# Will this change to a Trainium2 kernel pass its check?

The kernel runs 3 model parts in a row (wan, longf, mobilellm) on the 8 cores of one Trainium2 chip. It is written with Tile and Bass and kept as a source tree under src/, which a build step joins into one file. The check builds it, runs it in the instruction-level simulator with the race detector on, and compares the outputs with a reference. The source before the change passes.

## The change

~~~diff
--- a/src/wan/mod.py
+++ b/src/wan/mod.py
@@ -43,6 +43,8 @@
     nc, sb, vecs = kit.nc, kit.sb, kit.bank16(6)[:, 0:93]
     s.dve.after(s.pe, s.pe.did(nc.tensor.transpose(vecs, sb["vec_rows"][:, :], sb["ident"][0:93, 0:93])))
     s.dve.did(nc.vector.tensor_copy(sb["vecs"][:], vecs))
+    s.dve.after(s.dve)
+    s.dve.did(nc.vector.tensor_scalar(out=sb["vecs"][:, 12:24], in0=sb["vecs"][:, 12:24], scalar1=1.0, scalar2=None, op0=ALU.add))
     s.finish(s.dve, sb["vecs"], kit.ps[3])
     s.finish(s.pe, sb["vec_rows"], sb["ident"])
 def first(kit, s):
@@ -60,11 +62,10 @@
     return gather(kit, [rows(kit, "mod_a")], "R p f -> S (R p) f")
 def apply_first(kit, s, psum):
     nc, sb = kit.nc, kit.sb
-    add_up(kit, s, sb["mod_a_rows"][:, 0, :], psum)
-    s.dve.after(s.pe)
-    s.dve.did(nc.vector.tensor_tensor(out=sb["mod"][:, 0:24], in0=psum, in1=sb["vecs"][:, 0:24], op=ALU.add))
-    s.dve.after(s.dve)
-    return s.dve.did(nc.vector.tensor_scalar(out=sb["mod"][:, 12:24], in0=sb["mod"][:, 12:24], scalar1=1.0, scalar2=None, op0=ALU.add))
+    nc.tensor.matmul(psum, lhsT=sb["mod_a_rows"][:, 0, :], rhs=sb["halves"][:], start=True, stop=False)
+    s.act.after(s.pe, s.pe.did(nc.tensor.matmul(psum, lhsT=sb["ident_f"][:], rhs=sb["vecs"][:, 0:24], start=False, stop=True)))
+    s.finish(s.pe, sb["vecs"])
+    return s.act.did(nc.scalar.activation(sb["mod"][:, 0:24], psum, ACT.Copy))
 def second(kit, s, cols, half):
     partial(kit, s, ["w_mod_b0", "w_mod_b1", "w_mod_b2"], 1, range(12 * half, 12 * half + 12), cols, half == 1)
 def second_out(kit, s, cols, psum):
--- a/src/wan/norm.py
+++ b/src/wan/norm.py
@@ -14,92 +14,88 @@
         s.load("load_d", kit.sb[name], half(kit.sb[name], kit.ins[f"wan_{name}"], pid % 2, 0, 4), engine)
 def tile(kit, i):
     return kit.sb[f"x_half{i // 2}"][:, i % 2, :]
+class Measure:
+    def __init__(self, kit, s):
+        self.kit, self.s, self.roots = kit, s, {}
+        self.st = [kit.sb["ln_stat"][:, 21 * i:21 * i + 21] for i in range(C.TILES)]
+    def look(self, i):
+        for c in range(3):
+            stats(self.s, tile(self.kit, i), self.st[i], c, 3)
+        self.seen = moments(self.s, self.st[i], 3)
+        return self.seen
+    def root(self, i, seen):
+        self.s.act.after(self.s.dve, seen)
+        self.roots[i] = rsqrt(self.s, self.st[i][:, 20:21], self.st[i][:, 19:20], "eps6")
+    def divide(self, i):
+        self.s.dve.after(self.s.act, self.roots[i])
+        normalize(self.s, tile(self.kit, i), tile(self.kit, i), self.st[i][:, 18:19], self.st[i][:, 20:21])
+    def divide_by_act(self, i):
+        nc, (act, dve), mean, rstd = self.kit.nc, (self.s.act, self.s.dve), self.st[i][:, 18:19], self.st[i][:, 20:21]
+        dve.after(act, self.roots[i])
+        act.after(dve, dve.did(nc.vector.tensor_scalar(out=mean, in0=mean, scalar1=rstd, scalar2=-1.0, op0=ALU.mult, op1=ALU.mult)))
+        act.did(nc.scalar.activation(tile(self.kit, i), tile(self.kit, i), ACT.Identity, scale=rstd, bias=mean))
 def measure(kit):
     nc, sb = kit.nc, kit.sb
     with mod.spread_first(kit):
         with section(kit, "wan modulation a, norm") as s:
-            act, dve = s.act, s.dve
-            st = [sb["ln_stat"][:, 21 * i:21 * i + 21] for i in range(C.TILES)]
-            ends = {}
-            def look(i, other=None):
-                for c in range(3):
-                    stats(s, tile(kit, i), st[i], c, 3)
-                    if c == 0 and other is not None:
-                        mean, rstd = st[other][:, 18:19], st[other][:, 20:21]
-                        dve.after(act, ends[other])
-                        act.after(dve, dve.did(nc.vector.tensor_scalar(out=mean, in0=mean, scalar1=rstd, scalar2=-1.0, op0=ALU.mult, op1=ALU.mult)))
-                        act.did(nc.scalar.activation(tile(kit, other), tile(kit, other), ACT.Identity, scale=rstd, bias=mean))
-                moments(s, st[i], 3)
-                act.after(dve)
-                rsqrt(s, st[i][:, 20:21], st[i][:, 19:20], "eps6")
-                ends[i] = act.n
-            def divide(i):
-                dve.after(act, ends[i])
-                normalize(s, tile(kit, i), tile(kit, i), st[i][:, 18:19], st[i][:, 20:21])
+            x = Measure(kit, s)
             mod.condition(kit, s)
             nc.scalar.preload_act_table_set(EXP_SET)
             warm(kit, s, 2, 8)
-            look(0)
-            look(1, 0)
+            x.root(0, x.look(0))
+            seen = x.look(1)
+            x.divide_by_act(0)
+            x.root(1, seen)
             mod.vectors(kit, s)
             mod.first(kit, s)
-            s.sp.after(dve)
+            s.sp.after(s.dve)
             s.prefetch(2)
             load_rope(kit, s, nc.sync, kit.pid_sp)
             s.load("load_b", sb["mem"], [(sb["mem"][:], kit.ins["wan_mem"][:, :])])
             consts.load_pick(kit, s, nc.sync, kit.pid_sp)
-            look(2, 1)
-            s.finish(act, sb["x_half0"])
-            look(3)
-            divide(2)
-            divide(3)
-            s.finish(dve, sb["x_half1"])
-            s.finish(act, sb["ln_stat"], sb["eps6"])
+            x.divide_by_act(1)
+            s.finish(s.dve, sb["ln_stat"])
+            s.finish(s.act, sb["x_half0"], sb["ln_stat"], sb["eps6"])
             s.finish(s.pe, sb["heat"], kit.ps[1])
 class Turned:
     def __init__(self, kit, s):
-        self.kit, self.s, self.turned, self.emptied = kit, s, {}, {}
+        self.kit, self.s, self.turned, self.emptied, self.free = kit, s, {}, {}, {}
     def begin(self):
         kit, s = self.kit, self.s
-        warm(kit, s, 4, 14)
+        warm(kit, s, 4, 8)
         ready = mod.apply_first(kit, s, kit.bank(7)[:, 0:24])
-        s.act.after(s.dve, ready)
-        s.dve.after(s.dve, ready)
-        s.refill(s.dve, ready, "w_cq1")
+        self.free[7] = (s.act, ready)
+        s.refill(s.act, ready, "w_cq1")
+        return ready
+    def bank(self, b, k):
+        return 4 + k % 4 if b else k % 8
     def psum(self, b, k):
-        return self.kit.bank16(4 * b + k % 4)[:, 0:256]
+        return self.kit.bank16(self.bank(b, k))[:, 0:256]
     def turn(self, b, k):
         kit, pe = self.kit, self.s.pe
-        if k >= 4:
-            pe.after(*self.emptied[b, k - 4])
+        if self.bank(b, k) in self.free:
+            pe.after(*self.free[self.bank(b, k)])
         for a in range(2):
             last = kit.nc.tensor.transpose(self.psum(b, k)[:, a * 128:(a + 1) * 128], tile(kit, 2 * b + a)[:, k * 128:(k + 1) * 128], kit.sb["ident"][:])
         self.turned[b, k] = pe.did(last)
-    def modulate(self, b, k):
-        nc, sb, line, p = self.kit.nc, self.kit.sb, self.s.act if (k % 5 in (0, 2) if b else k < 8) else self.s.dve, self.psum(b, k)
+    def modulate(self, b, k, line):
+        nc, sb, p = self.kit.nc, self.kit.sb, self.psum(b, k)
         scale, shift, out = sb["mod"][:, 12 + k:13 + k], sb["mod"][:, k:k + 1], sb[f"h_t{b}"][:, k, :]
         line.after(self.s.pe, self.turned[b, k])
         if line is self.s.dve:
             n = line.did(nc.vector.tensor_scalar(out=out, in0=p, scalar1=scale, scalar2=shift, op0=ALU.mult, op1=ALU.add))
         else:
             n = line.did(nc.scalar.activation(out, p, ACT.Identity, scale=scale, bias=shift))
-        self.emptied[b, k] = (line, n)
-        self.s.touch(line, 4 * b + k % 4)
-    def run(self, b, ahead, step):
-        for k in range(C.KT + ahead):
-            if k < C.KT:
-                self.turn(b, k)
-                step()
-            if k >= ahead:
-                self.modulate(b, k - ahead)
+        self.emptied[b, k] = self.free[self.bank(b, k)] = (line, n)
+        self.s.touch(line, self.bank(b, k))
     def wait(self, b):
         for line in (self.s.act, self.s.dve):
             self.s.pe.after(line, max(n for (tiles, _), (by, n) in self.emptied.items() if tiles == b and by is line))
     def finish(self):
         s, sb = self.s, self.kit.sb
-        s.finish(s.pe, sb["x_half0"], sb["x_half1"], sb["ident"], sb["halves"], sb["mod_a_rows"], sb["heat"])
-        s.finish(s.dve, sb["mod"], sb["vecs"], sb["h_t0"], sb["h_t1"])
-        s.finish(s.act, sb["h_t0"], sb["h_t1"])
+        s.finish(s.pe, sb["x_half0"], sb["x_half1"], sb["ident"], sb["ident_f"], sb["halves"], sb["mod_a_rows"], sb["heat"])
+        s.finish(s.dve, sb["mod"], sb["h_t0"], sb["h_t1"], sb["x_half1"], sb["ln_stat"])
+        s.finish(s.act, sb["mod"], sb["h_t0"], sb["h_t1"], sb["ln_stat"], sb["eps6"])
 def rope_tables(kit, s):
     nc, sb = kit.nc, kit.sb
     for a in range(2):
--- a/src/wan/qkv.py
+++ b/src/wan/qkv.py
@@ -5,6 +5,7 @@
 from src.wan import config as C, memkv, mod, norm
 from src.wan.bias import bias_row
 QUERIES, KEYS = 0, 1
+BY_ACT = 7
 def project(kit, s, name, i, psum, step=lambda k: None):
     w = [s.weights(f"w_{name}{j}") for j in range(2)] if i == 0 else [kit.stream.get(f"w_{name}{j}") for j in range(2)]
     if name != "v":
@@ -53,13 +54,28 @@
     s.finish(s.dve, sb["raw"], sb["rope_a"], sb["rope_b"], sb["rot"], sb[gain], sb["cos2"], sb["sin2"])
 def queries(kit):
     with section(kit, "wan queries") as s:
-        tiles, at, left = norm.Turned(kit, s), [kit.bank(i)[:, 0:C.G] for i in range(C.TILES)], iter(range(C.KT))
+        tiles, x, at, left = norm.Turned(kit, s), norm.Measure(kit, s), [kit.bank(i)[:, 0:C.G] for i in range(C.TILES)], iter(range(C.KT))
+        act, dve = s.act, s.dve
         def turn(k):
             if k % 2 == 0 and (j := next(left, None)) is not None:
                 tiles.turn(1, j)
-                tiles.modulate(1, j)
-        tiles.begin()
-        tiles.run(0, 3, lambda: None)
+                tiles.modulate(1, j, act if j % 5 in (0, 2) else dve)
+        seen = [x.look(i) for i in (2, 3)]
+        ready = tiles.begin()
+        for k in range(8):
+            tiles.turn(0, k)
+        for k in range(BY_ACT):
+            tiles.modulate(0, k, act)
+            if k in (2, 4):
+                x.root(1 + k // 2, seen[k // 2 - 1])
+        for k in range(8, C.KT):
+            tiles.turn(0, k)
+        dve.after(act, ready)
+        for k in range(BY_ACT, C.KT):
+            tiles.modulate(0, k, dve)
+        for i in (2, 3):
+            x.divide(i)
+        s.pe.after(dve)
         for _ in range(2):
             turn(0)
         tiles.wait(0)
~~~

## Review

The diff moves the LayerNorm of tiles 2 and 3 from the section in norm.py's measure into queries, and replaces add_up in apply_first by two matmuls. This look reads src/wan/norm.py before the change, to see what the hunks leave in place: stats, moments, rsqrt and section imports. Which files define those helpers?

~~~text
$ cat -n src/wan/norm.py | sed -n '1,80p'
1	from src.common import consts
2	from src.common.base import ACT, ALU, EXP_SET
3	from src.common.lines import section
4	from src.common.norms import moments, normalize, rsqrt, stats
5	from src.common.warm import warm
6	from src.wan import config as C, mod
7	from src.wan.tokens import half
8	def load(kit, s, piece, *queues):
9	    x = kit.sb[f"x_half{piece}"]
10	    for i, (engine, pid) in enumerate(queues):
11	        s.load(f"load_x{piece}", x, half(x, kit.ins["wan_x"], pid % 2, 2 * piece, 2)[i::len(queues)], engine)
12	def load_rope(kit, s, engine, pid):
13	    for name in ("cos", "sin"):
14	        s.load("load_d", kit.sb[name], half(kit.sb[name], kit.ins[f"wan_{name}"], pid % 2, 0, 4), engine)
15	def tile(kit, i):
16	    return kit.sb[f"x_half{i // 2}"][:, i % 2, :]
17	def measure(kit):
18	    nc, sb = kit.nc, kit.sb
19	    with mod.spread_first(kit):
20	        with section(kit, "wan modulation a, norm") as s:
21	            act, dve = s.act, s.dve
22	            st = [sb["ln_stat"][:, 21 * i:21 * i + 21] for i in range(C.TILES)]
23	            ends = {}
24	            def look(i, other=None):
25	                for c in range(3):
26	                    stats(s, tile(kit, i), st[i], c, 3)
27	                    if c == 0 and other is not None:
28	                        mean, rstd = st[other][:, 18:19], st[other][:, 20:21]
29	                        dve.after(act, ends[other])
30	                        act.after(dve, dve.did(nc.vector.tensor_scalar(out=mean, in0=mean, scalar1=rstd, scalar2=-1.0, op0=ALU.mult, op1=ALU.mult)))
31	                        act.did(nc.scalar.activation(tile(kit, other), tile(kit, other), ACT.Identity, scale=rstd, bias=mean))
32	                moments(s, st[i], 3)
33	                act.after(dve)
34	                rsqrt(s, st[i][:, 20:21], st[i][:, 19:20], "eps6")
35	                ends[i] = act.n
36	            def divide(i):
37	                dve.after(act, ends[i])
38	                normalize(s, tile(kit, i), tile(kit, i), st[i][:, 18:19], st[i][:, 20:21])
39	            mod.condition(kit, s)
40	            nc.scalar.preload_act_table_set(EXP_SET)
41	            warm(kit, s, 2, 8)
42	            look(0)
43	            look(1, 0)
44	            mod.vectors(kit, s)
45	            mod.first(kit, s)
46	            s.sp.after(dve)
47	            s.prefetch(2)
48	            load_rope(kit, s, nc.sync, kit.pid_sp)
49	            s.load("load_b", sb["mem"], [(sb["mem"][:], kit.ins["wan_mem"][:, :])])
50	            consts.load_pick(kit, s, nc.sync, kit.pid_sp)
51	            look(2, 1)
52	            s.finish(act, sb["x_half0"])
53	            look(3)
54	            divide(2)
55	            divide(3)
56	            s.finish(dve, sb["x_half1"])
57	            s.finish(act, sb["ln_stat"], sb["eps6"])
58	            s.finish(s.pe, sb["heat"], kit.ps[1])
59	class Turned:
60	    def __init__(self, kit, s):
61	        self.kit, self.s, self.turned, self.emptied = kit, s, {}, {}
62	    def begin(self):
63	        kit, s = self.kit, self.s
64	        warm(kit, s, 4, 14)
65	        ready = mod.apply_first(kit, s, kit.bank(7)[:, 0:24])
66	        s.act.after(s.dve, ready)
67	        s.dve.after(s.dve, ready)
68	        s.refill(s.dve, ready, "w_cq1")
69	    def psum(self, b, k):
70	        return self.kit.bank16(4 * b + k % 4)[:, 0:256]
71	    def turn(self, b, k):
72	        kit, pe = self.kit, self.s.pe
73	        if k >= 4:
74	            pe.after(*self.emptied[b, k - 4])
75	        for a in range(2):
76	            last = kit.nc.tensor.transpose(self.psum(b, k)[:, a * 128:(a + 1) * 128], tile(kit, 2 * b + a)[:, k * 128:(k + 1) * 128], kit.sb["ident"][:])
77	        self.turned[b, k] = pe.did(last)
78	    def modulate(self, b, k):
79	        nc, sb, line, p = self.kit.nc, self.kit.sb, self.s.act if (k % 5 in (0, 2) if b else k < 8) else self.s.dve, self.psum(b, k)
80	        scale, shift, out = sb["mod"][:, 12 + k:13 + k], sb["mod"][:, k:k + 1], sb[f"h_t{b}"][:, k, :]
~~~

Lines 3 and 4 of norm.py answer it: section comes from src/common/lines.py, and moments, rsqrt and stats come from src/common/norms.py. Hazards so far: x.divide and x.look in queries use counts of s.act and s.dve, so waits rest on after, did and finish. What do after, did, finish, refill and touch do in src/common/lines.py?

~~~text
$ cat -n src/common/lines.py | sed -n '1,80p'
1	from contextlib import contextmanager
2	class Line:
3	    def __init__(self, engine, sem):
4	        self.engine, self.sem, self.n = engine, sem, 0
5	    def did(self, inst, by=1):
6	        inst.then_inc(self.sem, by)
7	        self.n += by
8	        return self.n
9	    def after(self, line, n=None):
10	        self.engine.wait_ge(line.sem, line.n if n is None else n)
11	class Section:
12	    def __init__(self, kit):
13	        nc, sem = kit.nc, kit.sems
14	        self.kit, self.done, self.loaded, self.read, self.groups, self.touched, self.recent = kit, {}, {}, {}, {}, {}, []
15	        self.pe, self.dve, self.act = Line(nc.tensor, sem["pe"]), Line(nc.vector, sem["dve"]), Line(nc.scalar, sem["act"])
16	        self.pool, self.sp = Line(nc.gpsimd, sem["pool"]), Line(nc.sync, sem["sp"])
17	    def finish(self, line, *tensors, n=None):
18	        self.done.setdefault((line.sem, line.n if n is None else n), []).extend(t[:] for t in tensors)
19	    def claim(self, line, *tensors):
20	        line.engine.clobber_nop([line.engine.lower_ap(t[:]) for t in tensors])
21	    def touch(self, line, *banks):
22	        for bank in banks:
23	            self.touched[line.sem, bank // 2] = line.n
24	    def load(self, group, tensor, parts, engine=None, reads=()):
25	        engine = engine or self.kit.nc.sync
26	        sem = self.kit.sems[group]
27	        entry = self.groups.setdefault(group, [sem, 0, []])
28	        for dst, src in parts:
29	            engine.dma_start(out=dst, in_=src).then_inc(sem, 16)
30	            entry[1] += 16
31	        entry[2] += [tensor, *reads]
32	    def weights(self, name, line=None):
33	        stream = self.kit.stream
34	        slot = stream.slot(name)
35	        if slot in self.loaded:
36	            (line or self.pe).engine.wait_ge(stream.sems[slot], self.loaded[slot])
37	        return stream.get(name)
38	    def drop(self, name, line=None, n=None, hold=False):
39	        stream, line = self.kit.stream, line or self.pe
40	        self.read[stream.slot(name)] = (line, line.n if n is None else n)
41	        stream.release(name)
42	        if not hold:
43	            self.refill()
44	    def release(self, name):
45	        self.kit.stream.release(name)
46	    def refill(self, line=None, n=None, upto=None, pace=None):
47	        stream = self.kit.stream
48	        if line:
49	            self.sp.after(line, n)
50	        while (slot := stream.free(upto)) is not None:
51	            if slot in self.read:
52	                self.sp.after(*self.read[slot])
53	            if pace and len(self.recent) >= pace:
54	                self.sp.engine.wait_ge(*self.recent[-pace])
55	            self.loaded[slot] = stream.issue(self.loaded.get(slot, 0))
56	            self.recent.append((stream.sems[slot], self.loaded[slot]))
57	    def prefetch(self, count, engine=None):
58	        stream = self.kit.stream
59	        for _ in range(count):
60	            slot = stream.free(None)
61	            self.loaded[slot] = stream.issue(engine=engine)
62	    def keep(self, *names, line=None):
63	        stream, line = self.kit.stream, line or self.pe
64	        for name in names:
65	            self.read[stream.slot(name)] = (line, line.n)
66	    def close(self):
67	        stream = self.kit.stream
68	        for slot, (line, n) in self.read.items():
69	            if slot not in self.loaded:
70	                self.finish(line, stream.slots[slot], n=n)
71	        for (sem, pair), n in self.touched.items():
72	            self.done.setdefault((sem, n), []).append(self.kit.ps[pair][:])
73	        for line in (self.pe, self.dve, self.act, self.pool, self.sp):
74	            if line.n:
75	                self.done.setdefault((line.sem, line.n), [])
76	        for sem, n, tensors in self.groups.values():
77	            self.done.setdefault((sem, n), []).extend(t[:] for t in tensors)
78	        for slot, n in self.loaded.items():
79	            self.done.setdefault((stream.sems[slot], n), []).append(stream.slots[slot][:])
80	@contextmanager
~~~

lines.py shows it: after is wait_ge on line.n or a given count, did adds 1 by default, refill with a line makes SP wait, finish records tensors in done under a (semaphore, count) pair, and close adds further entries to done. Hazards named: stats to moments order on DVE, rsqrt by ACT or DVE, and unreleased ln_stat. Which engine and count do moments, rsqrt, stats and normalize, imported in norm.py line 4, use?

~~~text
$ cat -n src/common/norms.py | sed -n '1,50p'
1	from src.common.base import ACT, ALU
2	def rsqrt(s, out, x, eps, scale=1.0):
3	    act = s.act
4	    act.did(act.engine.activation(out, x, ACT.Ln, bias=s.kit.sb[eps][0:x.shape[0], :], scale=scale))
5	    act.after(act)
6	    return act.did(act.engine.activation(out, out, ACT.Exp, scale=-0.5))
7	def rsqrt_once(s, out, x, eps, scale=1.0):
8	    return s.act.did(s.act.engine.activation(out, x, ACT.Abs_reciprocal_sqrt, bias=s.kit.sb[eps][0:x.shape[0], :], scale=scale))
9	def stats(s, x, st, c, chunks):
10	    n = x.shape[1] // chunks
11	    return s.dve.did(s.dve.engine.bn_stats(out=st[:, 6 * c:6 * c + 6], in_=x[:, c * n:(c + 1) * n]))
12	def moments(s, st, chunks):
13	    s.dve.after(s.dve)
14	    end = 6 * chunks
15	    return s.dve.did(s.dve.engine.bn_aggr(out=st[:, end:end + 2], in_=st[:, 0:end].rearrange("p (c s) -> p c s", s=6)))
16	def normalize(s, out, x, mean, rstd):
17	    return s.dve.did(s.dve.engine.tensor_scalar(out=out, in0=x, scalar1=mean, scalar2=rstd, op0=ALU.subtract, op1=ALU.mult))
~~~

The kernel's section function starts at lines.py line 80 and has not been printed. The hazard is what happens at a section's end: which engines wait, whether counts clear, and whether tensors named by no finish call are handed on. What does section do from line 80 of src/common/lines.py?

~~~text
$ cat -n src/common/lines.py | sed -n '80,120p'
80	@contextmanager
81	def section(kit, name):
82	    s = Section(kit)
83	    with kit.tc.tile_critical(name=name, done=s.done):
84	        yield s
85	        s.close()
~~~

norms.py lines 2-17 show stats, moments and normalize on DVE and rsqrt as two ACT operations with a self-wait; lines.py 80-85 hand s.done to tile_critical. The diff's mod.py hunks move the plus one into vectors and sum in PSUM. How do add_up, vectors, first and spread_first read and write vecs, mod and halves before the change?

~~~text
$ cat -n src/wan/mod.py | sed -n '1,80p'
1	from src.common.base import ACT, ALU, BF
2	from src.common.exchange import gather
3	from src.common.lines import section
4	from src.wan import config as C
5	def load_cond(kit, s, engine):
6	    s.load("load_l", kit.sb["cond_row"], [(kit.sb["cond_row"][:], kit.ins["wan_cond"][:, :])], engine)
7	def load_vectors(kit, s, engine):
8	    sb, ins = kit.sb, kit.ins
9	    rows, blocks = sb["vec_rows"], lambda x: x.rearrange("(a b) -> a b", b=128)
10	    s.load("load_a", rows, [
11	        (rows[0:72, :], blocks(ins["wan_b_mod"][:])), (rows[72:89, :], blocks(ins["wan_b_up"][0:2176])),
12	        (rows[89:90, :], blocks(ins["wan_b_up"][2112:2240])), (rows[90:93, :], blocks(ins["wan_b_v"][:])),
13	    ], engine)
14	def partial(kit, s, names, per, blocks, psum, last_of_all=True):
15	    views = [s.weights(n) for n in names]
16	    for b in blocks:
17	        for k in range(3):
18	            w = views[k // per][:, k % per, b * 128:b * 128 + 128]
19	            last = kit.nc.tensor.matmul(psum[:, b:b + 1], lhsT=w, rhs=kit.sb["cond"][:, k:k + 1], start=k == 0, stop=k == 2)
20	    s.pe.did(last)
21	    for n in names if last_of_all else ():
22	        s.drop(n, hold=True)
23	def rows_out(kit, s, cols, psum, rows, psum_out):
24	    nc, parts = kit.nc, rows.shape[1]
25	    s.dve.after(s.pe)
26	    s.dve.did(nc.vector.tensor_copy(cols, psum))
27	    s.pe.after(s.dve)
28	    for i in range(parts):
29	        last = nc.tensor.transpose(psum_out[:, 128 * i:128 * i + 128], cols[:, 12 * i:12 * i + 12], kit.sb["ident_f"][:])
30	    s.dve.after(s.pe, s.pe.did(last))
31	    s.dve.did(nc.vector.tensor_copy(rows, psum_out.rearrange("p (a f) -> p a f", a=parts)))
32	def add_up(kit, s, rows, psum):
33	    return s.pe.did(kit.nc.tensor.matmul(psum, lhsT=rows, rhs=kit.sb["halves"][:], start=True, stop=True))
34	def condition(kit, s):
35	    nc, sb, (pe, act), cond = kit.nc, kit.sb, (s.pe, s.act), kit.bank(7)[:, 0:3]
36	    for k in range(3):
37	        last = nc.tensor.matmul(cond[:, k:k + 1], lhsT=sb["cond_row"][0:1, k * 128:k * 128 + 128], rhs=sb["ones_sq"][0:1, 0:1], start=True, stop=True)
38	    act.after(pe, pe.did(last))
39	    act.did(nc.scalar.activation(sb["cond"][:], cond, ACT.Silu))
40	    s.finish(act, kit.ps[3])
41	    s.finish(pe, sb["cond_row"], sb["ones_sq"])
42	def vectors(kit, s):
43	    nc, sb, vecs = kit.nc, kit.sb, kit.bank16(6)[:, 0:93]
44	    s.dve.after(s.pe, s.pe.did(nc.tensor.transpose(vecs, sb["vec_rows"][:, :], sb["ident"][0:93, 0:93])))
45	    s.dve.did(nc.vector.tensor_copy(sb["vecs"][:], vecs))
46	    s.finish(s.dve, sb["vecs"], kit.ps[3])
47	    s.finish(s.pe, sb["vec_rows"], sb["ident"])
48	def first(kit, s):
49	    sb = kit.sb
50	    cols, rows = kit.bank(5)[:, 0:12], kit.bank(4)[0:12, 0:128]
51	    s.pe.after(s.act, 1)
52	    partial(kit, s, ["w_mod_a0", "w_mod_a1"], 2, range(12), cols)
53	    rows_out(kit, s, sb["mod_a"][:], cols, sb["mod_a_row"][:], rows)
54	    s.finish(s.dve, sb["mod_a"], sb["mod_a_row"], kit.ps[2])
55	    s.finish(s.pe, sb["cond"], sb["ident_f"])
56	def rows(kit, name):
57	    flat = lambda x: x[:].rearrange("p a f -> p (a f)")
58	    return flat(kit.sb[f"{name}_rows"]), flat(kit.sb[f"{name}_row"])
59	def spread_first(kit):
60	    return gather(kit, [rows(kit, "mod_a")], "R p f -> S (R p) f")
61	def apply_first(kit, s, psum):
62	    nc, sb = kit.nc, kit.sb
63	    add_up(kit, s, sb["mod_a_rows"][:, 0, :], psum)
64	    s.dve.after(s.pe)
65	    s.dve.did(nc.vector.tensor_tensor(out=sb["mod"][:, 0:24], in0=psum, in1=sb["vecs"][:, 0:24], op=ALU.add))
66	    s.dve.after(s.dve)
67	    return s.dve.did(nc.vector.tensor_scalar(out=sb["mod"][:, 12:24], in0=sb["mod"][:, 12:24], scalar1=1.0, scalar2=None, op0=ALU.add))
68	def second(kit, s, cols, half):
69	    partial(kit, s, ["w_mod_b0", "w_mod_b1", "w_mod_b2"], 1, range(12 * half, 12 * half + 12), cols, half == 1)
70	def second_out(kit, s, cols, psum):
71	    sb = kit.sb
72	    rows_out(kit, s, sb["mod_b"][:], cols, sb["mod_b_row"][:], psum)
73	    s.finish(s.dve, sb["mod_b"], sb["mod_b_row"], kit.ps[2], kit.ps[3])
74	    s.finish(s.pe, sb["cond"], sb["ident_f"])
75	def sums(kit, s):
76	    nc, sb, psum = kit.nc, kit.sb, kit.bank(6)[:, 0:48]
77	    for i in range(2):
78	        add_up(kit, s, sb["mod_b_rows"][:, i, :], psum[:, 24 * i:24 * i + 24])
79	    s.dve.after(s.pe)
80	    order = lambda x, names: x.rearrange(f"p ({names} b) -> p t i b", t=2, i=2)
~~~

mod.py lines 42-47 show vecs copied by DVE with finish after the copy, and lines 32-33 with the call at line 63 show add_up as one PE matmul on mod_a_rows and halves; lines 59-60 send the rows through gather, whose body was not shown. Hazards: ident_f, ln_stat, eps6 and x_half1 now serve in queries. Where are these tiles, vecs, halves and mod_a_rows placed, freed and shared?

~~~text
$ grep -rnE 'ln_stat|eps6|ident_f|"?vecs\b|halves|mod_a_rows|x_half|"mod"' src
src/landing.py:5:    ("mod_a_rows",), ("sum_rows",), ("mod_b_rows", "m_r_all"),
src/wan/norm.py:9:    x = kit.sb[f"x_half{piece}"]
src/wan/norm.py:16:    return kit.sb[f"x_half{i // 2}"][:, i % 2, :]
src/wan/norm.py:22:            st = [sb["ln_stat"][:, 21 * i:21 * i + 21] for i in range(C.TILES)]
src/wan/norm.py:34:                rsqrt(s, st[i][:, 20:21], st[i][:, 19:20], "eps6")
src/wan/norm.py:52:            s.finish(act, sb["x_half0"])
src/wan/norm.py:56:            s.finish(dve, sb["x_half1"])
src/wan/norm.py:57:            s.finish(act, sb["ln_stat"], sb["eps6"])
src/wan/norm.py:80:        scale, shift, out = sb["mod"][:, 12 + k:13 + k], sb["mod"][:, k:k + 1], sb[f"h_t{b}"][:, k, :]
src/wan/norm.py:100:        s.finish(s.pe, sb["x_half0"], sb["x_half1"], sb["ident"], sb["halves"], sb["mod_a_rows"], sb["heat"])
src/wan/norm.py:101:        s.finish(s.dve, sb["mod"], sb["vecs"], sb["h_t0"], sb["h_t1"])
src/wan/query.py:41:    scaled = rsqrt(s, total, total, "eps6", 1.0 / C.D)
src/wan/query.py:53:    s.finish(act, sb["square"], sb["eps6"])
src/wan/cross_output.py:37:            rsqrt(s, st[:, 20:21], st[:, 19:20], "eps6")
src/wan/cross_output.py:50:                scale, shift, out = sb["mod"][:, 48 + k:49 + k], sb["mod"][:, 36 + k:37 + k], sb[f"h2{k // 4}"][:, k % 4, :]
src/wan/cross_output.py:58:            s.finish(dve, sb["x2"], sb["x1"], sb["x2_h"], sb["stat"], sb["mod"])
src/wan/cross_output.py:59:            s.finish(act, sb["eps6"])
src/wan/plan.py:6:    ("vec_rows", [93, 128], BF, "w_mod", "w_ln"), ("vecs", [128, 93], F32, "w_mod", "w_up"),
src/wan/plan.py:7:    ("mod_a", [128, 12], F32, "w_mod", "w_ln"), ("mod_a_row", [12, 1, 128], F32, "w_mod", "w_q"), ("mod_a_rows", [96, 1, 128], F32, "w_mod", "w_q"),
src/wan/plan.py:10:    ("mod", [128, 72], F32, "w_mod", "w_co"),
src/wan/plan.py:17:    *((f"x_half{j}", [128, 2, D], BF, "w_mod", "w_q") for j in range(2)), ("ln_stat", [128, 84], F32, "w_mod", "w_ln"), *((f"h_t{b}", [128, KT, 256], BF, "w_q", "w_qkv") for b in range(2)),
src/wan/mod.py:29:        last = nc.tensor.transpose(psum_out[:, 128 * i:128 * i + 128], cols[:, 12 * i:12 * i + 12], kit.sb["ident_f"][:])
src/wan/mod.py:33:    return s.pe.did(kit.nc.tensor.matmul(psum, lhsT=rows, rhs=kit.sb["halves"][:], start=True, stop=True))
src/wan/mod.py:43:    nc, sb, vecs = kit.nc, kit.sb, kit.bank16(6)[:, 0:93]
src/wan/mod.py:44:    s.dve.after(s.pe, s.pe.did(nc.tensor.transpose(vecs, sb["vec_rows"][:, :], sb["ident"][0:93, 0:93])))
src/wan/mod.py:45:    s.dve.did(nc.vector.tensor_copy(sb["vecs"][:], vecs))
src/wan/mod.py:46:    s.finish(s.dve, sb["vecs"], kit.ps[3])
src/wan/mod.py:55:    s.finish(s.pe, sb["cond"], sb["ident_f"])
src/wan/mod.py:63:    add_up(kit, s, sb["mod_a_rows"][:, 0, :], psum)
src/wan/mod.py:65:    s.dve.did(nc.vector.tensor_tensor(out=sb["mod"][:, 0:24], in0=psum, in1=sb["vecs"][:, 0:24], op=ALU.add))
src/wan/mod.py:67:    return s.dve.did(nc.vector.tensor_scalar(out=sb["mod"][:, 12:24], in0=sb["mod"][:, 12:24], scalar1=1.0, scalar2=None, op0=ALU.add))
src/wan/mod.py:74:    s.finish(s.pe, sb["cond"], sb["ident_f"])
src/wan/mod.py:82:        out=order(sb["mod"][:, 24:72], "t i"), in0=order(psum, "i t"), in1=order(sb["vecs"][:, 24:72], "t i"), op=ALU.add))
src/wan/mod.py:83:    s.finish(s.pe, sb["halves"], sb["mod_b_rows"])
src/wan/mod.py:87:        last = kit.nc.tensor.transpose(kit.bank(7)[0:12, 128 * a:128 * a + 128], kit.sb["mod"][:, at:at + 12], kit.sb["ident_f"][:])
src/wan/mod.py:93:    dve.did(nc.vector.tensor_scalar(out=sb["mod"][:, 48:60], in0=sb["mod"][:, 48:60], scalar1=1.0, scalar2=None, op0=ALU.add))
src/wan/mod.py:94:    s.finish(dve, sb["mod"], sb["gate_rows"])
src/wan/mod.py:95:    s.finish(s.pe, sb["mod"], sb["ident_f"])
src/wan/up.py:46:            freed[m] = act.did(nc.scalar.activation(sb["hid"][rows, m, :], kit.bank(m % 8)[rows, 0:256], ACT.Gelu_apprx_tanh, bias=sb["vecs"][rows, 72 + m:73 + m]))
src/wan/up.py:50:        s.finish(act, sb["hid"], sb["vecs"], *kit.ps)
(86 lines in all)
~~~

The grep put vecs, mod_a_rows, mod, x_half and ln_stat in src/wan/plan.py lines 6-17; at line 17 ln_stat has the pair w_mod, w_ln while x_half has w_mod, w_q, and the diff holds no hunk there. Hazard: queries writes and reads ln_stat beyond its span. Which tiles in src/wan/plan.py begin at w_q?

~~~text
$ cat -n src/wan/plan.py | sed -n '1,60p'
1	from src.common.base import BF, F32
2	from src.wan.config import D, G, H, HALF, HEADS, HT, KT, TILES
3	STAGES = ["w_mod", "w_ln", "w_q", "w_qkv", "w_attn", "w_mix", "w_o", "w_cq", "w_cross", "w_co", "w_up", "w_down", "w_out"]
4	BUFFERS = [
5	    ("cond_row", [1, 384], BF, "w_mod", "w_ln"), ("cond", [128, 3], BF, "w_mod", "w_attn"),
6	    ("vec_rows", [93, 128], BF, "w_mod", "w_ln"), ("vecs", [128, 93], F32, "w_mod", "w_up"),
7	    ("mod_a", [128, 12], F32, "w_mod", "w_ln"), ("mod_a_row", [12, 1, 128], F32, "w_mod", "w_q"), ("mod_a_rows", [96, 1, 128], F32, "w_mod", "w_q"),
8	    ("mod_b", [128, 24], F32, "w_qkv", "w_qkv"), ("mod_b_row", [12, 2, 128], F32, "w_qkv", "w_attn"), ("mod_b_rows", [96, 2, 128], F32, "w_qkv", "w_attn"),
9	    ("gate_rows", [12, 2, 128], BF, "w_qkv", "w_attn"),
10	    ("mod", [128, 72], F32, "w_mod", "w_co"),
11	    ("mem", [128, D], BF, "w_mod", "w_qkv"), ("mem_t", [128, KT, 128], BF, "w_qkv", "w_qkv"),
12	    ("mk", [128, G], BF, "w_qkv", "w_qkv"), ("memkv", [128, 6, 128], BF, "w_qkv", "w_o"),
13	    ("memkv_all", [128, 8, 6, 128], BF, "w_qkv", "w_cross"),
14	    ("brow", [128, D], BF, "w_attn", "w_cq"), ("brow_g", [128, 768], BF, "w_mod", "w_qkv"),
15	    ("g_q", [128, G], BF, "w_mod", "w_qkv"), ("g_k", [128, G], BF, "w_mod", "w_qkv"), ("g_ck", [128, G], BF, "w_mod", "w_qkv"),
16	    ("g_cq", [128, D], BF, "w_attn", "w_cq"),
17	    *((f"x_half{j}", [128, 2, D], BF, "w_mod", "w_q") for j in range(2)), ("ln_stat", [128, 84], F32, "w_mod", "w_ln"), *((f"h_t{b}", [128, KT, 256], BF, "w_q", "w_qkv") for b in range(2)),
18	    ("cos", [128, TILES, 64], BF, "w_mod", "w_q"), ("sin", [128, TILES, 64], BF, "w_mod", "w_q"),
19	    ("cos2", [128, TILES, 64, 2], BF, "w_q", "w_qkv"), ("sin2", [128, TILES, 64, 2], BF, "w_q", "w_qkv"),
20	    ("raw", [128, 2, G], BF, "w_q", "w_qkv"), ("rope_a", [128, 2, G], BF, "w_q", "w_qkv"), ("rope_b", [128, 2, G], BF, "w_q", "w_qkv"),
21	    ("rot", [128, 2, TILES, G], BF, "w_q", "w_qkv"), ("square", [128, 512], BF, "w_q", "w_cq"),
22	    ("ssq", [128, 9], F32, "w_q", "w_qkv"), ("sum_row", [9, 128], F32, "w_qkv", "w_qkv"), ("sum_rows", [72, 128], F32, "w_qkv", "w_qkv"),
23	    ("rstd", [128, 9], F32, "w_qkv", "w_qkv"), ("stat", [128, 64], F32, "w_o", "w_co"),
24	    ("diag8", [128, 8, 128], BF, "w_qkv", "w_qkv"), ("diag4", [128, 4, 128], BF, "w_o", "w_cross"), ("diag_m", [128, 128], BF, "w_qkv", "w_qkv"),
25	    *((f"k_{o}{h}", [128, 512], BF, "w_qkv", "w_attn") for h in range(HEADS) for o in ("own", "oth")),
26	    ("v_own", [128, TILES, G], BF, "w_qkv", "w_attn"), ("v_oth", [128, TILES, G], BF, "w_qkv", "w_attn"),
27	    *((f"q_t{h}", [128, 512], BF, "w_qkv", "w_attn") for h in range(HEADS)),
28	    ("prob_wide", [128, 3, 1024], BF, "w_attn", "w_attn"), ("prob_t_wide", [128, 3, 1024], BF, "w_attn", "w_attn"),
29	    ("diag", [128, 3, 2, 128], BF, "w_attn", "m_attn"), ("att_stat", [128, 24], F32, "w_attn", "m_attn"),
30	    *((f"mix{h}", [128, 8, 64], BF, "w_attn", "w_mix") for h in range(3)), *((f"mix_all{h}", [128, 8, 64], BF, "w_attn", "w_o") for h in range(3)),
31	    ("x_own", [128, D], BF, "w_attn", "w_o"), ("gate2", [128, D], BF, "w_attn", "w_o"), ("gate5", [128, D], BF, "w_attn", "l_o"),
32	    ("x1", [128, D], F32, "w_o", "w_up"), ("b_co", [128, D], BF, "w_attn", "w_o"), ("b_down", [128, D], BF, "w_up", "w_up"), ("x1_b", [128, D], BF, "w_o", "w_o"), *((f"x1_t{c}", [128, 4, 128], BF, "w_o", "w_cq") for c in range(3)),
33	    ("q2", [128, D], BF, "w_o", "w_cq"), *((f"q2_t{c}", [128, 4, 128], BF, "w_o", "w_cross") for c in range(3)), ("cq", [128, 4], F32, "w_o", "w_cross"),
34	    ("p2", [128, H, 256], BF, "w_o", "w_cross"), ("p2_t", [128, 2 * H, 128], BF, "w_o", "w_cross"),
35	    *((f"cmix{c}", [128, 4, 128], BF, "w_o", "w_co") for c in range(3)), ("x2", [128, D], F32, "w_co", "l_o"),
36	    ("x2_h", [128, D], BF, "w_co", "w_co"), *((f"h2{o}{c}", [128, 4, 128], BF, "w_co", "w_up") for c in range(3) for o in ("", "_oth")),
37	    ("hid", [128, HT, 256], BF, "w_up", "l_o"), ("x2g", [128, 384], F32, "w_down", "l_o"),
38	    *((f"part{i}{o}", [128, HALF], BF, "w_down", "l_o") for i in range(2) for o in ("", "_oth")),
39	    *((f"y0_{h}", [128, HALF], BF, "w_down", "l_down") for h in ("lo", "hi")),
40	]
~~~

plan.py line 3 lists stages w_mod, w_ln, w_q in order; line 17 spans ln_stat from w_mod to w_ln, while cos2, sin2, raw, rope_a, rope_b, rot, square, ssq and h_t begin at w_q. The file does not show what a span does. Which lines read BUFFERS, and run queries and measure?

~~~text
$ grep -rnE 'BUFFERS|STAGES|stage\b|enter\(|\.queries|\.measure|w_ln"?\)|w_q"?\)|def place|alloc' src
src/wan/plan.py:3:STAGES = ["w_mod", "w_ln", "w_q", "w_qkv", "w_attn", "w_mix", "w_o", "w_cq", "w_cross", "w_co", "w_up", "w_down", "w_out"]
src/wan/plan.py:4:BUFFERS = [
src/wan/plan.py:5:    ("cond_row", [1, 384], BF, "w_mod", "w_ln"), ("cond", [128, 3], BF, "w_mod", "w_attn"),
src/wan/plan.py:6:    ("vec_rows", [93, 128], BF, "w_mod", "w_ln"), ("vecs", [128, 93], F32, "w_mod", "w_up"),
src/wan/plan.py:7:    ("mod_a", [128, 12], F32, "w_mod", "w_ln"), ("mod_a_row", [12, 1, 128], F32, "w_mod", "w_q"), ("mod_a_rows", [96, 1, 128], F32, "w_mod", "w_q"),
src/wan/plan.py:17:    *((f"x_half{j}", [128, 2, D], BF, "w_mod", "w_q") for j in range(2)), ("ln_stat", [128, 84], F32, "w_mod", "w_ln"), *((f"h_t{b}", [128, KT, 256], BF, "w_q", "w_qkv") for b in range(2)),
src/wan/plan.py:18:    ("cos", [128, TILES, 64], BF, "w_mod", "w_q"), ("sin", [128, TILES, 64], BF, "w_mod", "w_q"),
src/mobilellm/down.py:29:def placed(kit, r):
src/mobilellm/plan.py:3:STAGES = ["m_in", "m_qkv", "m_attn", "m_o", "m_up", "m_down", "m_out"]
src/mobilellm/plan.py:4:BUFFERS = [
src/schedule.py:16:FIRST, LAST = w_plan.STAGES[0], m_plan.STAGES[-1]
src/schedule.py:37:    norm.measure(kit)
src/schedule.py:38:    qkv.queries(kit)
src/schedule.py:91:        rows = [(*r, FIRST, LAST) for r in consts.ROWS] + w_plan.BUFFERS + l_plan.BUFFERS + m_plan.BUFFERS
src/schedule.py:92:        kit.sb = Arena(ctx, nc, rows, landing.GROUPS, w_plan.STAGES + l_plan.STAGES + m_plan.STAGES)
src/schedule.py:94:        kit.sems = {name: tc.alloc_semaphore(name) for name in ("pe", "dve", "act", "pool", "sp", *GROUPS_OF_LOADS)}
src/common/arena.py:14:def place(rows, stages, base, far):
src/common/arena.py:43:            nc.alloc_sbuf_tensor_at(f"ring{i}", [128, SLOT_BYTES // 2], BF, offset=base + i * SLOT_BYTES)
src/common/arena.py:51:                self.of[name] = nc.alloc_sbuf_tensor_at(name, list(shape), dtype, offset=base + at)
src/common/arena.py:55:            self.of[name] = nc.alloc_sbuf_tensor_at(name, list(shape), dtype, offset=base + at + offset)
src/common/stream.py:27:        self.sems = [kit.tc.alloc_semaphore(f"slot{i}") for i in range(RING_SLOTS)]
src/longf/plan.py:3:STAGES = ["l_in", "l_qkv", "l_attn", "l_o", "l_up", "l_down", "l_out"]
src/longf/plan.py:4:BUFFERS = [
src/build.py:181:    def place(name):
~~~

The grep shows schedule.py lines 37-38 running measure and then queries, and schedule.py lines 91-92 passing the plans' BUFFERS and STAGES to Arena, with allocation at fixed offsets in src/common/arena.py lines 43, 51 and 55. How does place in that file use the last stage, and can ln_stat's bytes go to a tile that begins at w_q?

~~~text
$ cat -n src/common/arena.py | sed -n '1,70p'
1	from src.common.base import BF, F32, U8, nbytes
2	ARENA_BYTES = 206 * 1024
3	RING_SLOTS, SLOT_BYTES = 20, 6144
4	PAD = 64
5	FAR = 5
6	def round_up(n):
7	    return (n + PAD - 1) // PAD * PAD
8	def plan(rows, stages, base):
9	    for far in range(FAR, 0, -1):
10	        out = place(rows, stages, base, far)
11	        if not isinstance(out, str):
12	            return out
13	    raise AssertionError(out)
14	def place(rows, stages, base, far):
15	    at = {s: i for i, s in enumerate(stages)}
16	    size_of = lambda r: round_up(nbytes(r[1], r[2]))
17	    life = lambda r: at[r[4]] - at[r[3]] + 1
18	    todo = sorted(rows, key=lambda r: (life(r) < len(stages), -life(r) * size_of(r), r[0]))
19	    placed, out = [], {}
20	    for name, shape, dtype, first, last in todo:
21	        lo, hi, size = at[first], at[last], round_up(nbytes(shape, dtype))
22	        assert lo <= hi and name not in out, name
23	        best = None
24	        for offset in sorted({0, *(o + s for o, s, _, _ in placed), *(o - size for o, _, _, _ in placed)}):
25	            if offset < 0 or offset + size > base:
26	                continue
27	            gap = far
28	            for o, s, a, b in placed:
29	                if o < offset + size and offset < o + s:
30	                    gap = min(gap, a - hi if a > hi else lo - b)
31	            if gap > 0 and (best is None or gap > best[0]):
32	                best = (gap, offset)
33	        if not best:
34	            return f"{name}: no {size} bytes at {first}..{last}"
35	        placed.append((best[1], size, lo, hi))
36	        out[name] = (best[1], shape, dtype)
37	    return out
38	class Arena:
39	    def __init__(self, ctx, nc, rows, groups, stages):
40	        region = ctx.enter_context(nc.sbuf_tensor("arena", [128, ARENA_BYTES], U8))
41	        base = nc.lookup_mloc(region).addr
42	        self.ring = [
43	            nc.alloc_sbuf_tensor_at(f"ring{i}", [128, SLOT_BYTES // 2], BF, offset=base + i * SLOT_BYTES)
44	            for i in range(RING_SLOTS)
45	        ]
46	        at, self.of, named = RING_SLOTS * SLOT_BYTES, {}, {r[0]: r for r in rows}
47	        for group in groups:
48	            size = 0
49	            for name in group:
50	                _, shape, dtype, _, _ = named.pop(name)
51	                self.of[name] = nc.alloc_sbuf_tensor_at(name, list(shape), dtype, offset=base + at)
52	                size = max(size, round_up(nbytes(shape, dtype)))
53	            at += size
54	        for name, (offset, shape, dtype) in plan(list(named.values()), stages, ARENA_BYTES - at).items():
55	            self.of[name] = nc.alloc_sbuf_tensor_at(name, list(shape), dtype, offset=base + at + offset)
56	        self.ps = [ctx.enter_context(nc.psum_tensor(f"ps{i}", [128, 1024], F32)) for i in range(4)]
57	    def __getitem__(self, name):
58	        return self.of[name]
~~~

arena.py lines 24-35 answer it: gap above zero between stages suffices, widest gap wins, so ln_stat may sit on a w_q tile; open. Another hazard: mod.py's diff makes ACT write mod in apply_first, and modulate on ACT waits for turned only, while rsqrt self-waits. Does the documentation say whether one engine's own write and read need a semaphore?

~~~text
$ grep -rnE 'same[- ]engine|same engine|race detector|in[- ]order|own (write|earlier|result)|back-to-back|pipelin' docs
(library or docs, not printed)
~~~

The grep leads to line 325 of docs/trainium-docs/engines/02-vector-engine.md, on reads after writes within one engine. Do the engine pages say whether an activation may read, as scale or bias, what an earlier ACT operation wrote with no semaphore wait?

~~~text
$ grep -rnE '(\bACT\b|Scalar|scalar|[Aa]ctivation|ScalarE).*(\brace|semaphore|read-after-write|RAW\b|relaxed|wait_ge|unordered)' docs/trainium-docs/engines
(library or docs, not printed)
~~~

Those lines led to 02-vector-engine.md line 325 again, and none exempts ACT. What decides is whether the simulator's race detector orders one engine's write before its own later read without a semaphore. Do lib/concourse sources and stubs state how same-engine pairs are treated?

~~~text
$ grep -rnE '[Ss]ame[- _]engine|[Rr]ace[ _-]?[Dd]etect.*(engine|order|semaphore|same)|detect_race.*(engine|order|same)|program order' lib/concourse
(library or docs, not printed)
~~~

The listing points to lib/concourse/race_detector.py, which describes semaphore-based checking; its lines did not state how same-engine pairs are treated, so this remains open. The weightiest hazard is ACT reading mod after its own Copy without a wait on ready; rsqrt's self-wait at norms.py line 5 makes a report likely. Does the check report a race on mod?

## Verdict

1. The change has PE add vecs in PSUM, with the plus one made in vectors, and has ACT copy the sum into mod. LayerNorm of tiles 2 and 3 moves into queries.
2. Before, DVE wrote mod (mod.py 65-67), and both ACT and DVE waited for ready (norm.py 66-67).
3. Now begin returns ready; DVE waits for it before its modulates, and PE waits for it before reusing bank 7, through free[7].
4. ACT's modulates for k = 0 to 6 wait on PE's turned[0, k]. The matching turns use banks 0 to 6, so those PE counts precede the wait for bank 7. Nothing there makes ACT wait for its own Copy before the first of them, yet activation reads mod as scale and bias. rsqrt does self-wait between dependent ACT operations (norms.py 4-6). That the detector reports the missing self-wait on ACT is likely, not read.
5. Banks: free keys a bank to its last modulate, and bank 7 at first to the Copy, so a turn into a bank found in free waits on that reader. root waits on seen, divide on roots, and PE on DVE before turning x_half1: closed by the diff with lines.py 9-10.
6. vecs: the plus one follows a DVE self-wait, and finish follows it in order. Cross-section waits were not read.
7. Open: ln_stat's span ends at w_ln (plan.py 17), and arena.py 24-35 may place it on a w_q tile; the offset was not worked out.
8. Step 4 weighs most: a data race on mod.

Forecast: data race.

## The check

~~~text
tile_stack_wan_longf_mobilellm.py: 49 modules, 2656 lines
E   concourse.bass_interp.WorkerRaceCondition: Worker process crashed during simulation: 2 (exit code 1), 3 (exit code 1), 4 (exit code 1), 5 (exit code 1), 6 (exit code 1), 7 (exit code 1), 8 (exit code 1)
E   Worker 2 raised bass_rust.RaceCondition: Single-core race (core 1)
E   READ(timed_kernel/mod_214) without proper synchronization with prior op WRITE(timed_kernel/mod_214) which is Activation instruction #20, but this READ is only synchronized with Activation instructions through #19.
E   Prior Instruction I-523 : ACT Activation wait:S[dve]>=19 out=[dt.float32@timed_kernel/mod_214_set:[[72, 128], [1, 24]]] in=[dt.float32@ps3_set+512:[[1024, 128], [1, 24]], 0, 1, 0] func=ActivationFunctionType.Copy  update:S[act]++1 layer=timed_kernel
E   Current Instruction I-573 : ACT Activation wait:S[pe]>=2 out=[dt.bfloat16@timed_kernel/h_t0_166_set:[[3072, 128], [1, 256]]] in=[dt.bfloat16@ps0_set:[[2048, 128], [1, 256]], dt.float32@timed_kernel/mod_214_set:[[72, 128], [1, 1]], dt.float32@timed_kernel/mod_214_set+12:[[72, 128], [1, 1]], 0] func=ActivationFunctionType.Identity  update:S[act]++1 layer=timed_kernel
E   Prior WRITE AP: PhysicalAccessPattern(ap=[[72, 128], [1, 24]], offset=0, dtype=dt.float32, dynamic_ap_info=None, memref='timed_kernel/mod_214', memsetref='timed_kernel/mod_214_set', shape_register=None, bass_ap=None)
E   Current READ AP: PhysicalAccessPattern(ap=[[72, 128], [1, 1]], offset=0, dtype=dt.float32, dynamic_ap_info=None, memref='timed_kernel/mod_214', memsetref='timed_kernel/mod_214_set', shape_register=None, bass_ap=None)
E   Shadow view of prior WRITE:183
E   Shadow view of current READ:195
E   Prior Instruction Traceback:
E     File "test_sim_stack_wan_longf_mobilellm.py", line 1161, in test_tile_stack_wan_longf_mobilellm
E       _rtest()
E     File "test_sim_stack_wan_longf_mobilellm.py", line 867, in test_tile_stack_wan_longf_mobilellm
E       _ret = tile_stack_wan_longf_mobilellm_kernel(tc, ins, outs)
E     File "src/main.py:7, in tile_stack_wan_longf_mobilellm_kernel
E       schedule__run(tc, ins, outs)
E     File "src/schedule.py:99, in schedule__run
E       schedule__wan_layer(kit, y0)
E     File "src/schedule.py:38, in schedule__wan_layer
E       wan_qkv__queries(kit)
E     File "src/wan/qkv.py:64, in wan_qkv__queries
E       ready = tiles.begin()
E     File "src/wan/norm.py:66, in begin
E       ready = wan_mod__apply_first(kit, s, kit.bank(7)[:, 0:24])
E     File "src/wan/mod.py:68, in wan_mod__apply_first
E       return s.act.did(nc.scalar.activation(sb["mod"][:, 0:24], psum, common_base__ACT.Copy))
E   Current Instruction Traceback:
E     File "test_sim_stack_wan_longf_mobilellm.py", line 1161, in test_tile_stack_wan_longf_mobilellm
E       _rtest()
E     File "test_sim_stack_wan_longf_mobilellm.py", line 867, in test_tile_stack_wan_longf_mobilellm
E       _ret = tile_stack_wan_longf_mobilellm_kernel(tc, ins, outs)
E     File "src/main.py:7, in tile_stack_wan_longf_mobilellm_kernel
E       schedule__run(tc, ins, outs)
E     File "src/schedule.py:99, in schedule__run
E       schedule__wan_layer(kit, y0)
E     File "src/schedule.py:38, in schedule__wan_layer
E       wan_qkv__queries(kit)
E     File "src/wan/qkv.py:68, in wan_qkv__queries
E       tiles.modulate(0, k, act)
E     File "src/wan/norm.py:88, in modulate
E       n = line.did(nc.scalar.activation(out, p, common_base__ACT.Identity, scale=scale, bias=shift))
E   caused by RuntimeError: in instruction I-573: OpDebugInfo(OpDebugInfoData { op_name: None, tensorizer_id: None, filename: Some("tile_stack_wan_longf_mobilellm.py"), lineno: Some(2298), bass_funcname: Some("wan_norm__Turned.modulate"), kernel_name: Some("test_tile_stack_wan_longf_mobilellm:timed_kernel"), 
E   (The other workers' errors are in this exception's `raised`, and on stderr.)
1 failed
~~~

## Finding the cause

The output answers the question: core 1 reports ACT I-573, from norm.py line 88, reading mod while synchronised through Activation instruction 19, though the Copy of mod.py line 68 is number 20. The cure belongs where begin, line 66, takes ready. Which lines of the changed norm.py stand between apply_first and the first modulate, and is any of them an ACT wait on ready?

~~~text
$ cat -n src/wan/norm.py | sed -n '58,100p'
58	            s.finish(s.act, sb["x_half0"], sb["ln_stat"], sb["eps6"])
59	            s.finish(s.pe, sb["heat"], kit.ps[1])
60	class Turned:
61	    def __init__(self, kit, s):
62	        self.kit, self.s, self.turned, self.emptied, self.free = kit, s, {}, {}, {}
63	    def begin(self):
64	        kit, s = self.kit, self.s
65	        warm(kit, s, 4, 8)
66	        ready = mod.apply_first(kit, s, kit.bank(7)[:, 0:24])
67	        self.free[7] = (s.act, ready)
68	        s.refill(s.act, ready, "w_cq1")
69	        return ready
70	    def bank(self, b, k):
71	        return 4 + k % 4 if b else k % 8
72	    def psum(self, b, k):
73	        return self.kit.bank16(self.bank(b, k))[:, 0:256]
74	    def turn(self, b, k):
75	        kit, pe = self.kit, self.s.pe
76	        if self.bank(b, k) in self.free:
77	            pe.after(*self.free[self.bank(b, k)])
78	        for a in range(2):
79	            last = kit.nc.tensor.transpose(self.psum(b, k)[:, a * 128:(a + 1) * 128], tile(kit, 2 * b + a)[:, k * 128:(k + 1) * 128], kit.sb["ident"][:])
80	        self.turned[b, k] = pe.did(last)
81	    def modulate(self, b, k, line):
82	        nc, sb, p = self.kit.nc, self.kit.sb, self.psum(b, k)
83	        scale, shift, out = sb["mod"][:, 12 + k:13 + k], sb["mod"][:, k:k + 1], sb[f"h_t{b}"][:, k, :]
84	        line.after(self.s.pe, self.turned[b, k])
85	        if line is self.s.dve:
86	            n = line.did(nc.vector.tensor_scalar(out=out, in0=p, scalar1=scale, scalar2=shift, op0=ALU.mult, op1=ALU.add))
87	        else:
88	            n = line.did(nc.scalar.activation(out, p, ACT.Identity, scale=scale, bias=shift))
89	        self.emptied[b, k] = self.free[self.bank(b, k)] = (line, n)
90	        self.s.touch(line, self.bank(b, k))
91	    def wait(self, b):
92	        for line in (self.s.act, self.s.dve):
93	            self.s.pe.after(line, max(n for (tiles, _), (by, n) in self.emptied.items() if tiles == b and by is line))
94	    def finish(self):
95	        s, sb = self.s, self.kit.sb
96	        s.finish(s.pe, sb["x_half0"], sb["x_half1"], sb["ident"], sb["ident_f"], sb["halves"], sb["mod_a_rows"], sb["heat"])
97	        s.finish(s.dve, sb["mod"], sb["h_t0"], sb["h_t1"], sb["x_half1"], sb["ln_stat"])
98	        s.finish(s.act, sb["mod"], sb["h_t0"], sb["h_t1"], sb["ln_stat"], sb["eps6"])
99	def rope_tables(kit, s):
100	    nc, sb = kit.nc, kit.sb
~~~

Lines 60-98 answer it: lines 67 and 68 pass ready to free and refill, and neither is an ACT wait; line 84 makes ACT wait for PE's turned alone. The patch puts an ACT wait on its own count ready into begin. Does the check still report a race on mod, or anything on ln_stat, whose placement is still open?

The message names ACT I-573, Identity at norm.py line 88, reading mod one column each for scale and bias, against ACT I-523, the Copy that writes mod columns 0 to 23 at mod.py line 68. I-523 is Activation instruction 20, and the read is synchronised only through 19. The old begin made ACT and DVE wait for DVE's ready. The change moved the write of mod to ACT and dropped the ACT wait, while the DVE wait stays as dve.after(act, ready) in queries. Line 84 waits on PE's turned, and the first turns, for k = 0 to 6, do not wait for ready, so the Copy's write may still be in flight when the next activation reads mod. An ACT wait on ready in begin closes this.

~~~diff
--- a/src/wan/norm.py
+++ b/src/wan/norm.py
@@ -65,6 +65,7 @@
         warm(kit, s, 4, 8)
         ready = mod.apply_first(kit, s, kit.bank(7)[:, 0:24])
         self.free[7] = (s.act, ready)
+        s.act.after(s.act, ready)
         s.refill(s.act, ready, "w_cq1")
         return ready
     def bank(self, b, k):
~~~

The race on mod should be gone, because ACT waits for its own Copy before any modulate, and the wait cannot block since the Copy stands ahead of it on ACT. The kernel likely passes; what stays open is ln_stat, whose span in plan.py still ends at w_ln.

~~~text
tile_stack_wan_longf_mobilellm.py: 49 modules, 2657 lines
E   concourse.bass_interp.WorkerRaceCondition: Worker process crashed during simulation: 1 (exit code 1), 3 (exit code 1), 4 (exit code 1), 5 (exit code 1), 7 (exit code 1)
E   Worker 1 raised bass_rust.RaceCondition: Single-core race (core 0)
E   WRITE(timed_kernel/h_t0_166) without proper synchronization with prior op READ(timed_kernel/ln_stat_280) which is DVE instruction #26, but this WRITE is only synchronized with DVE instructions through #22.
E   Prior Instruction I-506 : DVE BNStatsAggregate wait:S[dve]>=25 out=[dt.float32@timed_kernel/ln_stat_280_set+60:[[84, 128], [1, 2]]] in=[dt.float32@timed_kernel/ln_stat_280_set+42:[[84, 128], [1, 18]]]  update:S[dve]++1 layer=timed_kernel
E   Current Instruction I-576 : ACT Activation wait:S[pe]>=7 out=[dt.bfloat16@timed_kernel/h_t0_166_set+256:[[3072, 128], [1, 256]]] in=[dt.bfloat16@ps0_set+1024:[[2048, 128], [1, 256]], dt.float32@timed_kernel/mod_214_set+1:[[72, 128], [1, 1]], dt.float32@timed_kernel/mod_214_set+13:[[72, 128], [1, 1]], 0] func=ActivationFunctionType.Identity  update:S[act]++1 layer=timed_kernel
E   Prior READ AP: PhysicalAccessPattern(ap=[[84, 128], [1, 18]], offset=42, dtype=dt.float32, dynamic_ap_info=None, memref='timed_kernel/ln_stat_280', memsetref='timed_kernel/ln_stat_280_set', shape_register=None, bass_ap=None)
E   Current WRITE AP: PhysicalAccessPattern(ap=[[3072, 128], [1, 256]], offset=256, dtype=dt.bfloat16, dynamic_ap_info=None, memref='timed_kernel/h_t0_166', memsetref='timed_kernel/h_t0_166_set', shape_register=None, bass_ap=None)
E   Shadow view of prior READ:148
E   Shadow view of current WRITE:209
E   Prior Instruction Traceback:
E     File "test_sim_stack_wan_longf_mobilellm.py", line 1161, in test_tile_stack_wan_longf_mobilellm
E       _rtest()
E     File "test_sim_stack_wan_longf_mobilellm.py", line 867, in test_tile_stack_wan_longf_mobilellm
E       _ret = tile_stack_wan_longf_mobilellm_kernel(tc, ins, outs)
E     File "src/main.py:7, in tile_stack_wan_longf_mobilellm_kernel
E       schedule__run(tc, ins, outs)
E     File "src/schedule.py:99, in schedule__run
E       schedule__wan_layer(kit, y0)
E     File "src/schedule.py:38, in schedule__wan_layer
E       wan_qkv__queries(kit)
E     File "src/wan/qkv.py:63, in wan_qkv__queries
E       seen = [x.look(i) for i in (2, 3)]
E     File "src/wan/norm.py:24, in look
E       self.seen = common_norms__moments(self.s, self.st[i], 3)
E     File "src/common/norms.py:15, in common_norms__moments
E       return s.dve.did(s.dve.engine.bn_aggr(out=st[:, end:end + 2], in_=st[:, 0:end].rearrange("p (c s) -> p c s", s=6)))
E   Current Instruction Traceback:
E     File "test_sim_stack_wan_longf_mobilellm.py", line 1161, in test_tile_stack_wan_longf_mobilellm
E       _rtest()
E     File "test_sim_stack_wan_longf_mobilellm.py", line 867, in test_tile_stack_wan_longf_mobilellm
E       _ret = tile_stack_wan_longf_mobilellm_kernel(tc, ins, outs)
E     File "src/main.py:7, in tile_stack_wan_longf_mobilellm_kernel
E       schedule__run(tc, ins, outs)
E     File "src/schedule.py:99, in schedule__run
E       schedule__wan_layer(kit, y0)
E     File "src/schedule.py:38, in schedule__wan_layer
E       wan_qkv__queries(kit)
E     File "src/wan/qkv.py:68, in wan_qkv__queries
E       tiles.modulate(0, k, act)
E     File "src/wan/norm.py:89, in modulate
E       n = line.did(nc.scalar.activation(out, p, common_base__ACT.Identity, scale=scale, bias=shift))
E   caused by RuntimeError: in instruction I-576: OpDebugInfo(OpDebugInfoData { op_name: None, tensorizer_id: None, filename: Some("tile_stack_wan_longf_mobilellm.py"), lineno: Some(2299), bass_funcname: Some("wan_norm__Turned.modulate"), kernel_name: Some("test_tile_stack_wan_longf_mobilellm:timed_kernel"), 
E   (The other workers' errors are in this exception's `raised`, and on stderr.)
1 failed
~~~

The answer is that the race on mod no longer appears, but core 0 reports ACT writing h_t0 over ln_stat while DVE's bn_aggr may still read it; the placement left open in arena.py does put the two on shared bytes. The patch extends ln_stat's span in plan.py line 17 to w_q. Does the check then pass?

The message names I-576, ACT's Identity writing h_t0 from norm.py line 89, against I-506, bn_aggr reading ln_stat, DVE instruction 26; the write is synchronised with DVE only through 22. Two tiles with separate names thus share bytes. plan.py line 17 gives ln_stat the span w_mod to w_ln and h_t0 the span w_q to w_qkv, and arena.py lines 29-32 let rows overlap in memory when their stages are at least one apart. The change calls x.look for tiles 2 and 3 inside queries (qkv.py line 63), where h_t0 is also written, so ln_stat is live past its span. Extending that span to w_q makes lines 30-31 refuse any overlap with h_t0 and the other w_q tiles.

~~~diff
--- a/src/wan/plan.py
+++ b/src/wan/plan.py
@@ -14,7 +14,7 @@
     ("brow", [128, D], BF, "w_attn", "w_cq"), ("brow_g", [128, 768], BF, "w_mod", "w_qkv"),
     ("g_q", [128, G], BF, "w_mod", "w_qkv"), ("g_k", [128, G], BF, "w_mod", "w_qkv"), ("g_ck", [128, G], BF, "w_mod", "w_qkv"),
     ("g_cq", [128, D], BF, "w_attn", "w_cq"),
-    *((f"x_half{j}", [128, 2, D], BF, "w_mod", "w_q") for j in range(2)), ("ln_stat", [128, 84], F32, "w_mod", "w_ln"), *((f"h_t{b}", [128, KT, 256], BF, "w_q", "w_qkv") for b in range(2)),
+    *((f"x_half{j}", [128, 2, D], BF, "w_mod", "w_q") for j in range(2)), ("ln_stat", [128, 84], F32, "w_mod", "w_q"), *((f"h_t{b}", [128, KT, 256], BF, "w_q", "w_qkv") for b in range(2)),
     ("cos", [128, TILES, 64], BF, "w_mod", "w_q"), ("sin", [128, TILES, 64], BF, "w_mod", "w_q"),
     ("cos2", [128, TILES, 64, 2], BF, "w_q", "w_qkv"), ("sin2", [128, TILES, 64, 2], BF, "w_q", "w_qkv"),
     ("raw", [128, 2, G], BF, "w_q", "w_qkv"), ("rope_a", [128, 2, G], BF, "w_q", "w_qkv"), ("rope_b", [128, 2, G], BF, "w_q", "w_qkv"),
~~~

The arena should give ln_stat bytes that no tile live in w_q holds, so the report on h_t0 and ln_stat should go away. The kernel likely passes; a later fault in queries, hidden so far by the two races, remains possible.

~~~text
tile_stack_wan_longf_mobilellm.py: 49 modules, 2657 lines
Relative error of output 0 in the simulator: 2.553e-03
Relative error of output 1 in the simulator: 5.174e-03
Relative error of output 2 in the simulator: 6.191e-03
1 passed
~~~

The fix was run again with one part left out at a time (lines of the changed kernel):
- src/wan/norm.py:68: needed; without it: E   concourse.bass_interp.WorkerRaceCondition: Worker process crashed during simulation: 2 (exit code 1), 3 (exit code 1), 4 (exit code 1), 5 (exit code 1), 6 (exit code 1), 7 (exit code 1)
- src/wan/plan.py:17: needed; without it: E   concourse.bass_interp.WorkerRaceCondition: Worker process crashed during simulation: 1 (exit code 1), 2 (exit code 1), 4 (exit code 1), 5 (exit code 1), 6 (exit code 1), 7 (exit code 1), 8 (exit c

## Why

The change moved the write of mod columns 0 to 23 from DVE to ACT's Copy and dropped ACT's wait on ready. In norm.py, ACT's first modulate waited for PE's turned count but not for the Copy, and the first run reported a RaceCondition on mod. Separately, look for tiles 2 and 3 moved into queries, which writes h_t0, while plan.py still ended ln_stat at w_ln; the second run reported h_t0's write against ln_stat's read. Leaving out either repair brought back a WorkerRaceCondition.

The first patch left ln_stat's span at w_ln and was forecast as likely to pass; ln_stat shared bytes with h_t0.

In these runs, the kernel held where ACT waited for ready before modulating and ln_stat was unused in queries or spanned w_q, and failed where either condition was missing.

Read before the verdict: src/wan/norm.py:1-80, src/common/lines.py:1-80, src/common/norms.py:1-50, src/common/lines.py:80-120, src/wan/mod.py:1-80, src/wan/plan.py:1-60, src/common/arena.py:1-70.
